# Will this change to a Trainium2 kernel pass its check?

The kernel runs 3 model parts in a row (granite350, mixerl, yuan) on the 8 cores of one Trainium2 chip. It is written with Tile and Bass and kept as a source tree under src/, which a build step joins into one file. The check builds it, runs it in the instruction-level simulator with the race detector on, and compares the outputs with a reference. The source before the change passes.

## The change

~~~diff
--- a/src/common/exchange.py
+++ b/src/common/exchange.py
@@ -15,13 +15,14 @@
         self.send(out, src, repeat="R p f -> S p R f")
     def scatter(self, out, src):
         self.send(out[:], _flat(src[:], 1), rearrange="R p (S f) -> S p R f")
-    def pair(self, out, src):
-        sem = self._next()
-        out, src = (_flat(t, 1) for t in (out, src))
+    def pair(self, *transfers):
+        transfers = [(self._next(), *(_flat(t, 1) for t in each)) for each in transfers]
         for arm in self.tc.SwitchCoreId([mybir.EngineType.Pool], n=128):
             peer = get_cc_xor_peer_info(arm.logical % 128, 1)
-            self.cc.remote_dma(out.bitcast(I32), src.bitcast(I32), remote_sem=sem, pid=peer.peer_pid, routing_id=peer.peer_routing_id, dma_engine_mask=peer.peer_dma_mask)
-        self.cc.wait_inc(sem, bin(peer.peer_dma_mask).count("1"), acquire=[out])
+            for sem, out, src in transfers:
+                self.cc.remote_dma(out.bitcast(I32), src.bitcast(I32), remote_sem=sem, pid=peer.peer_pid, routing_id=peer.peer_routing_id, dma_engine_mask=peer.peer_dma_mask)
+        for sem, out, src in transfers:
+            self.cc.wait_inc(sem, bin(peer.peer_dma_mask).count("1"), acquire=[out])
     def gather(self, out, src):
         sem = self._next()
         for arm in self.tc.SwitchCoreId([mybir.EngineType.Pool], n=128):
--- a/src/granite350/mlp.py
+++ b/src/granite350/mlp.py
@@ -65,17 +65,16 @@
     S.act.mark(nc.scalar.activation(m.part[other, half], bank[other, :], ACT.Copy, scale=C.RESIDUAL))
     S.dve.wait(S.pe, mark)
     S.dve.mark(nc.vector.scalar_tensor_tensor(m.x1[own, half], bank[own, :], C.RESIDUAL, m.x1[own, half], op0=ALU.mult, op1=ALU.add))
-def early(S, nc, k, fills):
+def early(S, nc, k, came):
     m, ar = k.g, k.arena
     ready = [S.dve.mark(nc.vector.tensor_copy(m.xT[0][:, 4 * h : 4 * h + 4, 64:128], m.xr[0][:, 4 * h : 4 * h + 4, :])) for h in range(2)]
-    fills[0]()
+    came()
     factors(S, nc, k)
     S.act.mark(nc.scalar.copy(m.xT[1][:, :, 0:64], m.xr[1][:]))
     S.leave(S.act, m.xT[1], m.xr[1])
     marks = products(S, nc, k, EARLY, "w_gate", ready)
     S.act.wait(S.dve, k.factors_ready)
     gated = gate(S, nc, k, EARLY, marks)
-    fills[1]()
     hid = up(S, nc, k, EARLY, products(S, nc, k, EARLY, "w_up"), gated)
     ready = [flip(S, nc, k, EARLY, n, hid[n], line, copy) for n, (line, copy) in enumerate(((S.act, nc.scalar.copy), (S.dve, nc.vector.tensor_copy)))]
     for n in range(2):
--- a/src/granite350/order.py
+++ b/src/granite350/order.py
@@ -24,17 +24,18 @@
     with k.beats.section("granite_own") as S:
         attention.run(S, nc, k)
         mixout.run(S, nc, k)
-    for out, src in ((g.xr[0], g.xs[0]), (g.xr[1], g.xs[1]), (g.fr, g.fo)):
-        ex.pair(out[:], src[:])
+    ex.pair((g.xr[0][:], g.xs[0][:]))
+    ex.pair((g.xr[1][:], g.xs[1][:]), (g.fr[:], g.fo[:]))
     k.stream.batch("y_in3", sent=(*g.xs, g.fo))
-    def first():
+    def came():
         mixer_fold.scale(S, nc, k)
         S.pool.wait(S.dve, S.dve.n)
         blank(S, nc, k.y.y0)
     with k.beats.section("granite_early") as S:
-        mlp.early(S, nc, k, (first, lambda: fold.scale(S, nc, k, 0)))
-    ex.pair(g.got[mlp.rows(mlp.EARLY, True), :], g.part[mlp.rows(mlp.EARLY, False), :])
+        mlp.early(S, nc, k, came)
+    ex.pair((g.got[mlp.rows(mlp.EARLY, True), :], g.part[mlp.rows(mlp.EARLY, False), :]))
     with k.beats.section("granite_late_gate") as S:
+        fold.scale(S, nc, k, 0)
         mlp.late_gate(S, nc, k)
     fold.section(k, 0, 1, scaled=True)
 
--- a/src/mixerl/channels.py
+++ b/src/mixerl/channels.py
@@ -4,20 +4,15 @@
 from src.mixerl import config as C
 from src.yuan import fold as yuan_fold
 NORM_BANKS = (6, 7, 0)
-def factors(S, nc, k):
-    m, c = k.m, k.consts
-    for j in range(C.TILES):
-        last = nc.vector.bn_aggr(m.small[:, 16 * j : 16 * j + 2], m.x2full[:, :, 384 + 12 * j : 396 + 12 * j].bitcast(F32))
-    came = S.dve.mark(last)
-    S.pe.wait(S.dve, came)
-    warm.keep(S, nc, k, 5, 12)
+def factor(S, nc, k, j):
+    stats = k.m.small[:, 16 * j : 16 * j + 2]
+    came = S.dve.mark(nc.vector.bn_aggr(stats, k.m.x2full[j][:, :, 128:140].bitcast(F32)))
     S.pool.wait(S.dve, came)
-    var = m.small[:, 0 : 16 * C.TILES].rearrange("p (j s) -> p j s", s=16)[:, :, 1]
-    S.dve.wait(S.pool, norms.rsqrt(S, nc, var, var, 1.0, C.EPS, c.half[:].broadcast_to((128, C.TILES))))
-def apply(S, nc, k, j):
+    return came, norms.rsqrt(S, nc, stats[:, 1:2], stats[:, 1:2], 1.0, C.EPS, k.consts.half[:])
+def norm(S, nc, k, j, powered):
     m = k.m
-    src = m.x2full[:, :, 128 * j : 128 * j + 128]
-    return S.dve.mark(norms.apply(nc, m.hj[j][:].rearrange("p (c f) -> p c f", c=8), src, m.small[:, 16 * j : 16 * j + 2]))
+    S.dve.wait(S.pool, powered)
+    return S.dve.mark(norms.apply(nc, m.hj[j][:].rearrange("p (c f) -> p c f", c=8), m.x2full[j][:, :, 0:128], m.small[:, 16 * j : 16 * j + 2]))
 def turn(S, nc, k, j, normed):
     m, c = k.m, k.consts
     S.pe.wait(S.dve, normed)
@@ -57,10 +52,15 @@
     m, c, ar = k.m, k.consts, k.arena
     k.hT_ready = {}
     scaled = yuan_fold.scale(S, nc, k, 3)
-    factors(S, nc, k)
+    powered = []
     for j in C.FIRST:
-        turn(S, nc, k, j, apply(S, nc, k, j))
-    normed = apply(S, nc, k, 2)
+        came, power = factor(S, nc, k, j)
+        powered.append(power)
+        S.pe.wait(S.dve, came)
+        warm.keep(S, nc, k, 5, 6)
+    for j in C.FIRST:
+        turn(S, nc, k, j, norm(S, nc, k, j, powered[j]))
+    normed = norm(S, nc, k, 2, factor(S, nc, k, 2)[1])
     S.dve.wait(S.act, scaled)
     yuan_fold.add(S, nc, k, 3)
     up(S, nc, k, C.FIRST)
@@ -71,8 +71,7 @@
     k.gelu_done = []
     S.leave(S.pe, m.hT, c.ident, c.zeros, k.stream.tiles["m_up"], *ar.pairs[0:2], *m.hj)
     S.leave(S.act, m.hT, m.gc, m.b_up, *ar.pairs[0:2])
-    S.leave(S.dve, m.x2full, m.hT, m.small, *ar.pairs[0:2], *m.hj)
-    S.leave(S.pool, m.small, c.half)
+    S.leave(S.dve, *m.x2full, m.hT, m.small, *ar.pairs[0:2], *m.hj)
 def last(S, nc, k):
     m, ar = k.m, k.arena
     k.hT_ready = {j: (S.act, 0) for j in C.LAST}
--- a/src/mixerl/order.py
+++ b/src/mixerl/order.py
@@ -20,7 +20,8 @@
     k.stream.batch("m_down", sent=(m.hn, g.y0))
     with section("mixer_tokens") as S:
         tokens.run(S, nc, k)
-    ex.gather_rows(m.x2full, m.x2b)
+    for out, src in zip(m.x2full, m.x2b):
+        ex.gather_rows(out, src)
     yuan_fold.section(k, 1, 2)
     with section("granite_late_down") as S:
         mlp.late_down(S, nc, k)
@@ -29,9 +30,9 @@
         yuan_hidden.pad_weights(S, nc, k)
         for i in (6, 7):
             yuan_fold.diagonals(S, nc, k, i)
-    ex.pair(g.got[mlp.rows(mlp.LATE, True), :], g.part[mlp.rows(mlp.LATE, False), :])
+    ex.pair((g.got[mlp.rows(mlp.LATE, True), :], g.part[mlp.rows(mlp.LATE, False), :]))
     warm.waiting(k, 5, 12)
-    k.stream.batch("y_in6", sent=(m.x2b,))
+    k.stream.batch("y_in6", sent=m.x2b)
     with section("mixer_channels") as S:
         channels.first(S, nc, k)
     for j in C.FIRST:
--- a/src/mixerl/plan.py
+++ b/src/mixerl/plan.py
@@ -11,7 +11,7 @@
         hj=[at("kT", f"hj{i}", [128, 1024], at=2048 * i) for i in range(3)],
         hT=at("qT", "hT", [128, 8, 384], wide=True),
         gc=at("vx", "gc", [128, 4, 384]),
-        x2b=at("vx", "x2b", [128, 420], at=3072),
+        x2b=[at(cell, f"x2b{j}", [128, 140], at=a) for j, (cell, a) in enumerate((("xo", 1056), ("part", 1536), ("hT", 0)))],
         part=[at("rope_b", "part0", [128, 8, 128]), at("rope_b", "part1", [128, 8, 128], at=2048), at("hT", "part2", [128, 8, 128])],
         gt=at("mixT", "gt", [128, 4, 128]),
         h=at("mixT", "h", [128, 3, 128], at=1024),
@@ -21,7 +21,7 @@
         b_up=at("small2", "b_up", [128, 4], F32, 256),
         xt=recv(8192, "xt", [128, 3, 128]),
         ht=recv(8960, "ht", [128, 3, 128]),
-        x2full=recv(9728, "x2full", [128, 8, 420]),
+        x2full=[recv(9728 + 2240 * j, f"x2full{j}", [128, 8, 140]) for j in range(3)],
         got=[recv(16448 + 2048 * j, f"got{j}", [128, 8, 128]) for j in range(3)],
         y1=[recv(22592, "y1a", [128, 8, 2, 128]), recv(26688, "y1b", [128, 8, 128])],
     )
--- a/src/mixerl/tokens.py
+++ b/src/mixerl/tokens.py
@@ -20,12 +20,10 @@
             last = nc.tensor.matmul(places[j], lhsT=down[:, i, 128 * j : 128 * j + 128], rhs=m.gt[:, i, :], start=i == 0 and j < 2, stop=i == 3 and j != 1)
     S.dve.wait(S.pe, S.pe.mark(last))
     for j in range(3):
-        last = nc.vector.scalar_tensor_tensor(m.x2b[:, 128 * j : 128 * j + 128], places[j], k.b_td[:, j : j + 1], m.xt[:, j, :], op0=ALU.add, op1=ALU.add)
-    S.dve.settle(last)
-    for j in range(3):
-        last = nc.vector.bn_stats(m.x2b[:, 384 + 12 * j : 396 + 12 * j].bitcast(F32), m.x2b[:, 128 * j : 128 * j + 128])
-    S.dve.mark(last)
-    S.leave(S.dve, m.x2b)
+        x2b = m.x2b[j]
+        S.dve.settle(nc.vector.scalar_tensor_tensor(x2b[:, 0:128], places[j], k.b_td[:, j : j + 1], m.xt[:, j, :], op0=ALU.add, op1=ALU.add))
+        S.dve.mark(nc.vector.bn_stats(x2b[:, 128:140].bitcast(F32), x2b[:, 0:128]))
+        S.leave(S.dve, x2b)
     for j in range(3):
         last = nc.vector.scalar_tensor_tensor(m.x2[:, j, :], places[j], k.b_td[:, j : j + 1], m.xt[:, j, :], op0=ALU.add, op1=ALU.add)
     S.dve.settle(last)
--- a/src/setup.py
+++ b/src/setup.py
@@ -40,7 +40,7 @@
     k.beats = Beats(tc)
     k.sems = {n: tc.alloc_semaphore(f"in_{n}") for n in ("x", "cos", "sin", "gains", "late", "rows", *k.rows)}
     g, m, y = k.g, k.m, k.y
-    buffers = [g.kall, g.vall, *g.xr, g.fr, g.got, m.xt, m.ht, m.x2full, *m.got, *m.y1, *y.got, y.y0, *y.y2]
+    buffers = [g.kall, g.vall, *g.xr, g.fr, g.got, m.xt, m.ht, *m.x2full, *m.got, *m.y1, *y.got, y.y0, *y.y2]
     stack.enter_context(tc.manual_schedule())
     k.ex = Exchange(tc, stack, buffers, 26)
     return k
~~~

## Review

The diff splits x2full and x2b into three tiles each, moves x2b into the cells xo, part and hT, and lets pair carry several transfers. Which lines of src name x2b, x2full, the pair call, the semaphore count of Exchange or the cells xo, part and hT?

~~~text
$ grep -rnE 'x2b|x2full|\.pair\(|Exchange|_next|"xo"|"part"|"hT"|"vx"|settle|wait_inc' src
src/common/section.py:8:    def settle(self, inst):
src/common/consts.py:32:        p.settle(g.memset(self.ident[:], 0.0))
src/common/consts.py:34:        p.settle(g.memset(self.half[:], -0.5))
src/common/consts.py:39:        p.settle(g.memset(edge, 0.0))
src/common/consts.py:40:        p.settle(g.affine_select(out=edge, in_=edge, compare_op=ALU.is_ge, fill=self.big, base=7, pattern=[[-1, 264]], channel_multiplier=8))
src/common/consts.py:41:        return p.settle(g.tensor_copy(self.ahead[96:128], self.edge[96:128, bass.ds(7 - pid, 256)]))
src/common/consts.py:47:        done = S.dve.settle(nc.vector.tensor_copy(self.cols[:, 32 : 32 + n], out))
src/common/exchange.py:4:class Exchange:
src/common/exchange.py:9:        sem = self._next()
src/common/exchange.py:11:        self.cc.wait_inc(sem, inc, acquire=[out])
src/common/exchange.py:19:        sem = self._next()
src/common/exchange.py:24:        self.cc.wait_inc(sem, bin(peer.peer_dma_mask).count("1"), acquire=[out])
src/common/exchange.py:26:        sem = self._next()
src/common/exchange.py:35:                self.cc.wait_inc(sem, sum(bin(m).count("1") for m in masks), acquire=[out])
src/common/exchange.py:36:    def _next(self):
src/common/norms.py:5:    S.pool.settle(nc.gpsimd.tensor_scalar(out, in_, scale, eps, op0=ALU.mult, op1=ALU.add))
src/common/norms.py:15:    S.dve.settle(last)
src/results.py:4:        S.pool.settle(nc.gpsimd.memset(t[:], 0.0))
src/setup.py:4:from src.common.exchange import Exchange
src/setup.py:43:    buffers = [g.kall, g.vall, *g.xr, g.fr, g.got, m.xt, m.ht, m.x2full, *m.got, *m.y1, *y.got, y.y0, *y.y2]
src/setup.py:45:    k.ex = Exchange(tc, stack, buffers, 26)
src/granite350/query.py:18:        S.dve.settle(rope.products(nc, k, ar.bank(3 + kv)[:, 0:256], a, b))
src/granite350/probs.py:53:    S.dve.settle(nc.vector.reciprocal(inv, out[:, :, 64]))
src/granite350/mlp.py:12:    S.dve.settle(nc.vector.tensor_copy(small[:, 8:10], k.r2.broadcast_to((128, 2))))
src/granite350/mlp.py:108:        k.y0_ready.append((line, line.settle(eng.tensor_tensor(m.y0[own, half], m.got[own, half], m.x1[own, half], op=ALU.add))))
src/granite350/order.py:28:        ex.pair(out[:], src[:])
src/granite350/order.py:36:    ex.pair(g.got[mlp.rows(mlp.EARLY, True), :], g.part[mlp.rows(mlp.EARLY, False), :])
src/granite350/front.py:26:    S.dve.settle(nc.vector.tensor_copy(rows[:, 0].rearrange("p (j g i) -> p j g i", j=2, g=4), one))
src/granite350/front.py:34:    S.dve.settle(nc.vector.tensor_copy(c.cols[:, 0:16], c.gains[0][:]))
src/granite350/front.py:62:    S.dve.settle(rope.products(nc, k, ar.bank(2)[:, 0:256], a, b))
src/granite350/front.py:67:    S.dve.settle(nc.vector.tensor_copy(rows, c.ahead[96:128].unsqueeze(1).broadcast_to((32, 16, 256))))
src/granite350/plan.py:11:        hT=at("hT", "hT", [128, 8, 128]),
src/granite350/plan.py:17:        vx=at("vx", "vx", [128, 8, 4, 65]),
src/granite350/plan.py:30:        xs=[at(cell, f"xs{e}", [128, 8, 64]) for e, cell in enumerate(("xo", "part"))],
src/granite350/plan.py:32:        xT=[at("hT", "xT0", [128, 8, 128]), at("qT", "xT1", [128, 8, 128], at=2048)],
src/granite350/plan.py:39:        part=at("xs", "part", [128, 1024]),
src/granite350/keys.py:11:    S.dve.settle(nc.vector.tensor_copy(flat(m.kT, q), bank[0:64, :]))
src/granite350/keys.py:16:    second = S.pool.settle(nc.gpsimd.tensor_copy(flat(m.kTp, r), flat(m.kT, r)[:, 0:768]))
src/mixerl/tokens.py:6:        t = S.dve.settle(nc.vector.tensor_tensor(m.h[:], src[:], vec[:].unsqueeze(1).broadcast_to((128, 3, 128)), op=op))
src/mixerl/tokens.py:23:        last = nc.vector.scalar_tensor_tensor(m.x2b[:, 128 * j : 128 * j + 128], places[j], k.b_td[:, j : j + 1], m.xt[:, j, :], op0=ALU.add, op1=ALU.add)
(63 lines in all)
~~~

The grep put the class Exchange and its semaphore counter _next in src/common/exchange.py, and showed Exchange(tc, stack, buffers, 26) in src/setup.py:45. Each tile of x2full now takes a gather of its own. How does _next hand out semaphores, and what does gather_rows do with its destination and its count?

~~~text
$ cat -n src/common/exchange.py | sed -n '1,60p'
1	from concourse import mybir
2	from concourse.replica_groups import get_cc_xor_peer_info
3	from src.common.types import ALL, I32
4	class Exchange:
5	    def __init__(self, tc, stack, buffers, count):
6	        self.tc, self.k = tc, 0
7	        self.cc = stack.enter_context(tc.collective(replica_groups=ALL, shared_outs=[b[:] for b in buffers], sems=count))
8	    def send(self, out, src, **pattern):
9	        sem = self._next()
10	        inc = self.cc.remote_dma_broadcast_einops(out, src, remote_sem=sem, **pattern)
11	        self.cc.wait_inc(sem, inc, acquire=[out])
12	    def gather_rows(self, out, src):
13	        src = src[:].bitcast(I32)
14	        out, src = (_flat(t, n) for t, n in ((out[:].bitcast(I32), 2), (src, 1)))
15	        self.send(out, src, repeat="R p f -> S p R f")
16	    def scatter(self, out, src):
17	        self.send(out[:], _flat(src[:], 1), rearrange="R p (S f) -> S p R f")
18	    def pair(self, out, src):
19	        sem = self._next()
20	        out, src = (_flat(t, 1) for t in (out, src))
21	        for arm in self.tc.SwitchCoreId([mybir.EngineType.Pool], n=128):
22	            peer = get_cc_xor_peer_info(arm.logical % 128, 1)
23	            self.cc.remote_dma(out.bitcast(I32), src.bitcast(I32), remote_sem=sem, pid=peer.peer_pid, routing_id=peer.peer_routing_id, dma_engine_mask=peer.peer_dma_mask)
24	        self.cc.wait_inc(sem, bin(peer.peer_dma_mask).count("1"), acquire=[out])
25	    def gather(self, out, src):
26	        sem = self._next()
27	        for arm in self.tc.SwitchCoreId([mybir.EngineType.Pool], n=128):
28	            core = arm.logical % 128
29	            rank = core % 8
30	            if rank:
31	                peer = get_cc_xor_peer_info(core, rank)
32	                self.cc.remote_dma(out[:, rank - 1, :], src, remote_sem=sem, pid=peer.peer_pid, routing_id=peer.peer_routing_id, dma_engine_mask=peer.peer_dma_mask)
33	            else:
34	                masks = [get_cc_xor_peer_info(core + r, r).peer_dma_mask for r in range(1, 8)]
35	                self.cc.wait_inc(sem, sum(bin(m).count("1") for m in masks), acquire=[out])
36	    def _next(self):
37	        self.k += 1
38	        return self.cc.sems[self.k - 1]
39	def _flat(ap, dims):
40	    names = "abcd"[: len(ap.shape) - 1]
41	    kept, merged = names[: dims - 1], names[dims - 1 :]
42	    return ap.rearrange(f"p {' '.join(names)} -> p {' '.join(kept)} ({' '.join(merged)})") if len(merged) > 1 else ap
~~~

exchange.py:36-38 takes cc.sems in turn, one per transfer, and gather_rows sends through one semaphore with one wait for its own destination. The changed loop sends three gathers where one went before. Which lines make exchanges, whose total with two more must stay within the 26 of src/setup.py:45?

~~~text
$ grep -rnE 'ex\.(pair|gather|gather_rows|scatter|send)\b|ex = |k\.ex\b|\bex\b' src
src/setup.py:45:    k.ex = Exchange(tc, stack, buffers, 26)
src/granite350/order.py:6:    nc, g, c, ex = k.nc, k.g, k.consts, k.ex
src/granite350/order.py:21:        ex.send(out[:], src[:], **rows_to_all)
src/granite350/order.py:28:        ex.pair(out[:], src[:])
src/granite350/order.py:36:    ex.pair(g.got[mlp.rows(mlp.EARLY, True), :], g.part[mlp.rows(mlp.EARLY, False), :])
src/mixerl/order.py:9:    nc, g, m, ex, section = k.nc, k.g, k.m, k.ex, k.beats.section
src/mixerl/order.py:14:    ex.send(m.ht[:], m.hn[0:EARLY, :], **own)
src/mixerl/order.py:15:    ex.send(m.xt[:], g.y0[0:EARLY, :], **own)
src/mixerl/order.py:23:    ex.gather_rows(m.x2full, m.x2b)
src/mixerl/order.py:32:    ex.pair(g.got[mlp.rows(mlp.LATE, True), :], g.part[mlp.rows(mlp.LATE, False), :])
src/mixerl/order.py:38:        ex.scatter(m.got[j], m.part[j])
src/mixerl/order.py:48:    ex.gather_rows(m.y1[0], m.y1o[0])
src/mixerl/order.py:52:    ex.scatter(m.got[2], m.part[2])
src/yuan/order.py:5:    nc, m, y, ex, section = k.nc, k.m, k.y, k.ex, k.beats.section
src/yuan/order.py:13:    ex.gather(y.y0[:], k.g.y0[:])
src/yuan/order.py:18:        ex.scatter(y.got[i], y.part[i])
src/yuan/order.py:20:            ex.gather_rows(m.y1[1], m.y1o[1])
src/yuan/order.py:24:        ex.gather(y.y2[i][:], y.out[i][:])
~~~

The list shows exchanges in three order files, some inside loops, so the total is not yet known. In mixerl/order.py, what stands between writes of x2b, its gathers and the sections that reuse its new cells, and in which loop does line 38 run?

~~~text
$ cat -n src/mixerl/order.py | sed -n '1,56p'
1	from src.common import warm
2	from src.granite350 import mlp
3	from src.granite350.config import EARLY
4	from src.mixerl import channels, hand, output, tokens
5	from src.mixerl import config as C
6	from src.yuan import fold as yuan_fold
7	from src.yuan import hidden as yuan_hidden
8	def run(k):
9	    nc, g, m, ex, section = k.nc, k.g, k.m, k.ex, k.beats.section
10	    own = dict(rearrange="R (j i) (S f) -> S (i R) j f", sizes={"i": 16})
11	    with section("mixer_hand") as S:
12	        mlp.output(S, nc, k, mlp.EARLY)
13	        hand.run(S, nc, k)
14	    ex.send(m.ht[:], m.hn[0:EARLY, :], **own)
15	    ex.send(m.xt[:], g.y0[0:EARLY, :], **own)
16	    with section("granite_late_up") as S:
17	        mlp.late_up(S, nc, k)
18	        S.pool.mark(nc.gpsimd.tensor_copy(k.consts.ident32[:], k.consts.ident[:]))
19	        S.leave(S.pool, k.consts.ident, k.consts.ident32)
20	    k.stream.batch("m_down", sent=(m.hn, g.y0))
21	    with section("mixer_tokens") as S:
22	        tokens.run(S, nc, k)
23	    ex.gather_rows(m.x2full, m.x2b)
24	    yuan_fold.section(k, 1, 2)
25	    with section("granite_late_down") as S:
26	        mlp.late_down(S, nc, k)
27	    yuan_fold.section(k, 2, 3)
28	    with section("yuan_pad") as S:
29	        yuan_hidden.pad_weights(S, nc, k)
30	        for i in (6, 7):
31	            yuan_fold.diagonals(S, nc, k, i)
32	    ex.pair(g.got[mlp.rows(mlp.LATE, True), :], g.part[mlp.rows(mlp.LATE, False), :])
33	    warm.waiting(k, 5, 12)
34	    k.stream.batch("y_in6", sent=(m.x2b,))
35	    with section("mixer_channels") as S:
36	        channels.first(S, nc, k)
37	    for j in C.FIRST:
38	        ex.scatter(m.got[j], m.part[j])
39	    k.stream.batch("y_in7", sent=m.part[0:2])
40	    with section("mixer_last") as S:
41	        scaled = yuan_fold.scale(S, nc, k, 4)
42	        channels.last(S, nc, k)
43	        mlp.output(S, nc, k, mlp.LATE)
44	        S.dve.wait(S.act, scaled)
45	        yuan_fold.add(S, nc, k, 4)
46	    with section("mixer_output") as S:
47	        output.first(S, nc, k)
48	    ex.gather_rows(m.y1[0], m.y1o[0])
49	    k.stream.batch("y_down2", sent=m.y1o[0:1])
50	    with section("mixer_down2") as S:
51	        channels.down(S, nc, k, 2)
52	    ex.scatter(m.got[2], m.part[2])
53	    with section("yuan_fold5") as S:
54	        yuan_fold.run(S, nc, k, (5,))
55	        yuan_fold.on_pe(S, nc, k, 6, (0, 1, 2), S.act, nc.scalar.copy)
56	        yuan_fold.on_pe(S, nc, k, 7, (3, 6, 7), S.dve, nc.vector.tensor_copy)
~~~

From the same list of exchanges, src/yuan/order.py holds lines 13, 18, 20 and 24. Which of them run in loops, which bears on whether 26 semaphores still suffice for the two more gathers?

~~~text
$ cat -n src/yuan/order.py | sed -n '1,30p'
1	from src.mixerl import output as mixer_output
2	from src.yuan import config as C
3	from src.yuan import hidden, norm, output
4	def run(k):
5	    nc, m, y, ex, section = k.nc, k.m, k.y, k.ex, k.beats.section
6	    with section("yuan_hidden") as S:
7	        norm.turn(S, nc, k)
8	        hidden.run(S, nc, k)
9	        S.pe.wait(S.dve, k.hid_done[3])
10	        mixer_output.last(S, nc, k, bank=0)
11	        for h in range(2):
12	            hidden.down(S, nc, k, 0, h, first=True)
13	    ex.gather(y.y0[:], k.g.y0[:])
14	    for i, (t, h) in enumerate(C.UNITS):
15	        if t:
16	            with section(f"yuan_down{h}") as S:
17	                hidden.down(S, nc, k, t, h)
18	        ex.scatter(y.got[i], y.part[i])
19	        if i == 1:
20	            ex.gather_rows(m.y1[1], m.y1o[1])
21	    for i in range(len(C.UNITS)):
22	        with section(f"yuan_output{i}") as S:
23	            output.run(S, nc, k, i)
24	        ex.gather(y.y2[i][:], y.out[i][:])
~~~

Yuan makes gathers and scatters over C.UNITS, whose length is not printed yet. New hazards: x2b tiles in xo, part and hT may meet live tiles, part2 shares hT at 0, and semaphores may run out. In granite350/plan.py, named by the first grep, which tiles lie in those three cells and how large are they?

~~~text
$ cat -n src/granite350/plan.py | sed -n '1,60p'
1	from types import SimpleNamespace
2	from src.common.arena import RECV
3	from src.common.types import BF, F32
4	ORDER = "(h p k) -> p h k"
5	def tensors(ar):
6	    def at(cell, name, shape, dtype=BF, at=0):
7	        return ar.cell(cell, "g_" + name, shape, dtype, at)
8	    return SimpleNamespace(
9	        x=at("x", "x", [128, 1024]),
10	        y0=at("y0", "y0", [128, 1024]),
11	        hT=at("hT", "hT", [128, 8, 128]),
12	        rope_a=at("rope_a", "rope_a", [128, 1024], F32),
13	        rope_b=at("rope_b", "rope_b", [128, 1024], F32),
14	        kr=at("kr", "kr", [128, 256]),
15	        v=at("v", "v", [128, 256]),
16	        qr=at("qr", "qr", [128, 1024]),
17	        vx=at("vx", "vx", [128, 8, 4, 65]),
18	        kT=at("kT", "kT", [128, 4, 8, 128]),
19	        kTp=ar.place("g_kTp", [128, 4, 6, 128], BF, RECV + 36928),
20	        qT=at("qT", "qT", [128, 4, 8, 4, 16]),
21	        p=[at("p", f"p{i}", [128, 512], at=1024 * i) for i in range(4)],
22	        mixT=at("mixT", "mixT", [128, 2, 4, 128]),
23	        mixN=at("mixN", "mixN", [128, 2, 4, 2, 64]),
24	        small=at("small", "small", [128, 64], F32),
25	        mrow=at("small", "mrow", [128, 16], at=256),
26	        junk0=at("mixT", "junk0", [128, 1024]),
27	        x1=at("rope_a", "x1", [128, 1024], F32),
28	        hidT=at("rope_b", "hidT", [128, 4, 4, 128]),
29	        x1b=at("qr", "x1b", [128, 1024]),
30	        xs=[at(cell, f"xs{e}", [128, 8, 64]) for e, cell in enumerate(("xo", "part"))],
31	        xr=[ar.place(f"g_xr{e}", [128, 8, 64], BF, RECV + 28736 + 1024 * e) for e in range(2)],
32	        xT=[at("hT", "xT0", [128, 8, 128]), at("qT", "xT1", [128, 8, 128], at=2048)],
33	        got=ar.place("g_got", [128, 1024], BF, RECV),
34	        fr=ar.place("g_fr", [128, 1], F32, RECV + 30784),
35	        fo=at("small2", "fo", [128, 1], F32, 448),
36	        sg=[at("p", f"sg{i}", [128, 512], F32, 2048 * i) for i in range(2)],
37	        hid=[at("mixN", f"hid{i}", [128, 512], at=1024 * i) for i in range(2)],
38	        junk=at("qT", "junk", [128, 1024]),
39	        part=at("xs", "part", [128, 1024]),
40	        kall=ar.place("g_kall", [128, 8, 256], BF, RECV),
41	        vall=ar.place("g_vall", [128, 8, 256], BF, RECV + 4096),
42	    )
43	def tile(x, t):
44	    return x.rearrange("p (h c k) -> p h k c", h=2, k=4)[:, t // 4, t % 4, :]
45	def loads(stream, w):
46	    def rows(name, h, cols=slice(0, 1024)):
47	        return w[name].rearrange("(h p k) n -> p h k n", h=2, k=4)[:, h, :, cols]
48	    def narrow(name):
49	        part = (w[name].rearrange("(h p k) n -> p h (k n)", h=2, k=4), lambda t: t[:].rearrange("p (h k) n -> p h (k n)", h=2))
50	        stream.add(name, [128, 8, 256], [part])
51	    def queries(n):
52	        parts = [(rows("w_q", h, slice(512 * n, 512 * n + 512)), lambda t, h=h: t[:, 4 * h : 4 * h + 4, :]) for h in range(2)]
53	        stream.add(f"w_q{n}", [128, 8, 512], parts)
54	    narrow("w_k")
55	    queries(0)
56	    narrow("w_v")
57	    queries(1)
58	    wo = w["w_o"].rearrange("(kp kv g e) n -> kp kv e g n", kp=2, kv=2, g=4)
59	    for kp in range(2):
60	        stream.add(f"w_o{kp}", [128, 4, 1024], [(wo[kp, kv], lambda t, kv=kv: t[64 * kv : 64 * kv + 64]) for kv in range(2)])
~~~

granite350/plan.py puts xs0 at 0 of xo and xs1 at 0 of part, 128 by 8 by 64 each, and hT and xT0 at 0 of hT; g.part lies in cell xs, not in part. Which lines set the sizes of the cells, and which line defines FIRST?

~~~text
$ grep -rnE 'def (cell|place|_place|at|tensors|recv)\b|at\("(xo|part|hT|small2)"|\(cell,|"(xo|part)"|\b(xo|part|hT|mrow)=|UNITS =|FIRST|LAST|xT\[|x2b|RECV =|shared|CELLS|\.hT\b|\bxo\b' src
src/common/arena.py:5:CELLS = dict(
src/common/arena.py:6:    x=2048, y0=2048, hT=2048, rope_a=4096, rope_b=4096, kr=512, v=512, qr=2048, vx=4160, kT=8192, qT=4096, p=4096,
src/common/arena.py:7:    mixT=2048, mixN=2048, small=512, small2=512, xs=2080, xo=2080, part=2048,
src/common/arena.py:15:        for name, size in CELLS.items():
src/common/arena.py:20:    def place(self, name, shape, dtype, offset):
src/common/arena.py:22:    def cell(self, cell, name, shape, dtype, at=0, wide=False):
src/common/stream.py:23:    def place(self, n):
src/common/exchange.py:7:        self.cc = stack.enter_context(tc.collective(replica_groups=ALL, shared_outs=[b[:] for b in buffers], sems=count))
src/granite350/query.py:16:        S.dve.wait(S.pe, accumulate(S, nc, ar.bank(3 + kv)[:, 0:256], [(m.hT[:, i, :], w_q[:, i, cols]) for i in range(8)]))
src/granite350/query.py:21:    S.dve.wait(S.pe, accumulate(S, nc, ar.bank(5)[:, 0:256], [(m.hT[:, i, :], w_v[:, i, :]) for i in range(8)]))
src/granite350/query.py:25:    S.leave(S.pe, m.hT, m.qr, c.ident, c.zeros, *ar.pairs, w_q, w_v)
src/granite350/query.py:26:    S.leave(S.dve, m.hT, m.rope_a, m.rope_b, m.qr, m.qT, m.small, k.cos, k.sin, *ar.pairs)
src/granite350/query.py:36:    return accumulate(S, nc, k.arena.bank(bank), [(k.g.hT[:, i, :], wq[:, i, :]) for i in range(8)])
src/granite350/mlp.py:20:    x, marks = k.g.xT[e], []
src/granite350/mlp.py:70:    ready = [S.dve.mark(nc.vector.tensor_copy(m.xT[0][:, 4 * h : 4 * h + 4, 64:128], m.xr[0][:, 4 * h : 4 * h + 4, :])) for h in range(2)]
src/granite350/mlp.py:73:    S.act.mark(nc.scalar.copy(m.xT[1][:, :, 0:64], m.xr[1][:]))
src/granite350/mlp.py:74:    S.leave(S.act, m.xT[1], m.xr[1])
src/granite350/mlp.py:84:    S.leave(S.dve, m.xT[0], m.xr[0], m.x1, m.hidT, *m.hid, *m.sg, m.small, *ar.pairs)
src/granite350/front.py:52:        flipped.append(S.dve.mark(nc.vector.tensor_tensor(m.hT[:, 4 * h : 4 * h + 4, :], src, gain, op=ALU.mult)))
src/granite350/front.py:57:        done = accumulate(S, nc, ar.bank(2)[:, 0:256], [(m.hT[:, i, :], w[:, i, :]) for i in range(4 * h, 4 * h + 4)], first=h == 0, last=h == 1)
src/granite350/mixout.py:19:            last = nc.tensor.matmul(ar.bank(4 + n), lhsT=m.mixT[:, kp, g, :], rhs=wo[:, g, 512 * n : 512 * n + 512], start=kp + g == 0, stop=kp == 1 and g == 3)
src/granite350/mixout.py:54:    nc.scalar.copy(m.xT[0][:, :, 0:64], m.xs[0][:])
src/granite350/mixout.py:61:    S.act.mark(nc.scalar.copy(m.xT[1][:, :, 64:128], m.xs[1][:]))
src/granite350/plan.py:5:def tensors(ar):
src/granite350/plan.py:6:    def at(cell, name, shape, dtype=BF, at=0):
src/granite350/plan.py:7:        return ar.cell(cell, "g_" + name, shape, dtype, at)
src/granite350/plan.py:11:        hT=at("hT", "hT", [128, 8, 128]),
src/granite350/plan.py:25:        mrow=at("small", "mrow", [128, 16], at=256),
src/granite350/plan.py:30:        xs=[at(cell, f"xs{e}", [128, 8, 64]) for e, cell in enumerate(("xo", "part"))],
src/granite350/plan.py:32:        xT=[at("hT", "xT0", [128, 8, 128]), at("qT", "xT1", [128, 8, 128], at=2048)],
src/granite350/plan.py:35:        fo=at("small2", "fo", [128, 1], F32, 448),
src/granite350/plan.py:39:        part=at("xs", "part", [128, 1024]),
src/granite350/attention.py:27:    S.leave(S.pe, m.hT, k.stream.tiles["w_q1"], m.kall, m.kT, m.kTp, m.qT, m.mrow, m.vx, m.qr, m.mixN, c.ident, c.zeros, *m.p)
src/granite350/attention.py:50:        out = m.mixT[:, kp].rearrange("p g (j i) -> p g j i", j=8)[:, :, 4 * half : 4 * half + 4, :]
src/build.py:181:    def place(name):
src/mixerl/tokens.py:23:        last = nc.vector.scalar_tensor_tensor(m.x2b[:, 128 * j : 128 * j + 128], places[j], k.b_td[:, j : j + 1], m.xt[:, j, :], op0=ALU.add, op1=ALU.add)
src/mixerl/tokens.py:26:        last = nc.vector.bn_stats(m.x2b[:, 384 + 12 * j : 396 + 12 * j].bitcast(F32), m.x2b[:, 128 * j : 128 * j + 128])
src/mixerl/tokens.py:28:    S.leave(S.dve, m.x2b)
src/mixerl/config.py:5:FIRST, LAST = (0, 1), (2,)
src/mixerl/order.py:23:    ex.gather_rows(m.x2full, m.x2b)
(71 lines in all)
~~~

arena.py:6-7 gives xo 2080, part 2048 and hT 2048, and mixerl/config.py:5 gives FIRST two entries; UNITS was not shown, nor was the list complete. The diff's own hunk puts x2b0 at 1056 of xo, x2b1 at 1536 of part and x2b2 at 0 of hT. Which mixer tiles lie there too?

~~~text
$ cat -n src/mixerl/plan.py | sed -n '1,48p'
1	from types import SimpleNamespace
2	from src.common.arena import RECV
3	from src.common.types import BF, F32
4	def tensors(ar):
5	    def at(cell, name, shape, dtype=BF, at=0, wide=False):
6	        return ar.cell(cell, "m_" + name, shape, dtype, at, wide)
7	    def recv(at, name, shape):
8	        return ar.place("m_" + name, shape, BF, RECV + at)
9	    return SimpleNamespace(
10	        hn=at("x", "hn", [128, 1024]),
11	        hj=[at("kT", f"hj{i}", [128, 1024], at=2048 * i) for i in range(3)],
12	        hT=at("qT", "hT", [128, 8, 384], wide=True),
13	        gc=at("vx", "gc", [128, 4, 384]),
14	        x2b=at("vx", "x2b", [128, 420], at=3072),
15	        part=[at("rope_b", "part0", [128, 8, 128]), at("rope_b", "part1", [128, 8, 128], at=2048), at("hT", "part2", [128, 8, 128])],
16	        gt=at("mixT", "gt", [128, 4, 128]),
17	        h=at("mixT", "h", [128, 3, 128], at=1024),
18	        x2=at("part", "x2", [128, 3, 128], F32),
19	        y1o=[at("kr", "y1o0", [128, 2, 128]), at("v", "y1o1", [128, 128])],
20	        small=at("small2", "small", [128, 64], F32),
21	        b_up=at("small2", "b_up", [128, 4], F32, 256),
22	        xt=recv(8192, "xt", [128, 3, 128]),
23	        ht=recv(8960, "ht", [128, 3, 128]),
24	        x2full=recv(9728, "x2full", [128, 8, 420]),
25	        got=[recv(16448 + 2048 * j, f"got{j}", [128, 8, 128]) for j in range(3)],
26	        y1=[recv(22592, "y1a", [128, 8, 2, 128]), recv(26688, "y1b", [128, 8, 128])],
27	    )
28	def loads(stream, w, *names):
29	    tok = [
30	        (w["w_tu0"].rearrange("(k p) n -> p k n", p=128), lambda t: t[:, 0:1536].rearrange("p (k n) -> p k n", k=3)),
31	        (w["w_td0"].rearrange("(k p) n -> p k n", p=128), lambda t: t[:, 1536:3072].rearrange("p (k n) -> p k n", k=4)),
32	    ]
33	    every = {
34	        "m_tok": ([128, 3072], tok),
35	        "m_up": ([128, 8, 512], [(w["w_c0up"].rearrange("(p k) n -> p k n", p=128), lambda t: t[:])]),
36	        "m_down": ([128, 4, 1024], [(w["w_c0down"].rearrange("(k p) n -> p k n", p=128), lambda t: t[:])]),
37	    }
38	    for name in names:
39	        stream.add(name, *every[name])
~~~

mixerl/plan.py shows x2 of 3 by 128 F32 in part, thus bytes 0 to 1536, and part2 at 0 of hT; no mixer tile lies in xo. The old exchanges number 16 plus two per unit. How are the units made up, and which yuan tiles lie in xo, part and hT?

~~~text
$ grep -rnE 'UNITS|cell|at\(|"(xo|part|hT)"|\.leave\(S\.pool|rsqrt|\.half' src/yuan
src/yuan/norm.py:19:    k.r_ready = norms.rsqrt(S, nc, m.small[:, 2:4], m.small[:, 0:2], 1 / C.HALF, C.EPS, c.half[:].broadcast_to((128, 2)))
src/yuan/norm.py:34:    S.leave(S.pool, m.small, c.half)
src/yuan/config.py:5:UNITS = [(t, h) for t in range(TILES) for h in range(2)]
src/yuan/output.py:6:    reduce.run(S, nc, c.ident, ar.bank(6 + i % 2)[:, 0:128], [m.got[i][:, q, :] for q in range(8)], own[:, C.UNITS[i][0], :], m.out[i][:])
src/yuan/order.py:14:    for i, (t, h) in enumerate(C.UNITS):
src/yuan/order.py:21:    for i in range(len(C.UNITS)):
src/yuan/plan.py:6:    def at(cell, name, shape, dtype=BF, at=0):
src/yuan/plan.py:7:        return ar.cell(cell, "y_" + name, shape, dtype, at)
src/yuan/plan.py:11:        yT=at("rope_b", "yT", [128, 8, 256]),
src/yuan/plan.py:12:        rt=at("qr", "rt", [128, 2, 128], F32),
src/yuan/plan.py:13:        rb=at("qr", "rb", [128, 256], F32, 1024),
src/yuan/plan.py:14:        junk=[at("xs", "junk0", [128, 1024]), at("xo", "junk1", [128, 1024])],
src/yuan/plan.py:15:        hid=at("vx", "hid", [128, 6, 256]),
src/yuan/plan.py:16:        tg=[at("mixT", f"tg{i}", [128, 256], F32, 1024 * i) for i in range(2)],
src/yuan/plan.py:17:        tu=[at("mixN", f"tu{i}", [128, 256], F32, 1024 * i) for i in range(2)],
src/yuan/plan.py:18:        sg=[at("x", f"sg{i}", [128, 256], F32, 1024 * i) for i in range(2)],
src/yuan/plan.py:19:        part=[at("kT", f"part{i}", [128, 1024], at=2048 * i) for i in range(4)],
src/yuan/plan.py:20:        out=[at("vx", f"out{i}", [128, 128], at=3072 + 256 * i) for i in range(4)],
src/yuan/plan.py:21:        small=at("small", "small", [128, 8], F32),
src/yuan/plan.py:22:        diag=[at("qr", "diag0", [128, 2, 128]), at("part", "diag1", [128, 2, 128], at=1536)],
src/yuan/fold.py:22:    S.leave(S.pool, k.y.diag[i % 2], ident, k.consts.cols)
src/yuan/hidden.py:66:    S.leave(S.pool, w)
src/yuan/hidden.py:69:    S.leave(S.pool, k.y.hid)
~~~

Units come in pairs (t, h), and xo holds only yuan junk1 in this list beside the tiles read. The decisive hit: y diag1 is 128 by 2 by 128 at 1536 of part, the start of x2b1, and yuan_pad makes diagonals 6 and 7 before y_in6 names x2b as sent. Which lines of arena, section and stream bear on such reuse?

~~~text
$ grep -rnE 'leave|sent|release|retire|acquire|alloc|sched|def (batch|cell|place|wait|mark|settle|section|__exit__|__enter__|_)|depend|with_|tile\(|after|free|overlap|reuse|last_|\.tiles|yield' src/common
src/common/warm.py:8:    S.leave(S.pe, c.ident, c.zeros, k.arena.pairs[bank // 2])
src/common/warm.py:9:def waiting(k, bank, count):
src/common/section.py:2:    def __init__(self, eng, sem):
src/common/section.py:4:    def mark(self, inst):
src/common/section.py:8:    def settle(self, inst):
src/common/section.py:11:    def wait(self, line, n):
src/common/section.py:16:    def __init__(self, tc, sems, name):
src/common/section.py:20:    def __enter__(self):
src/common/section.py:24:    def __exit__(self, *exc):
src/common/section.py:29:    def leave(self, line, *tensors):
src/common/section.py:33:    def __init__(self, tc):
src/common/section.py:35:        self.sets = [[tc.alloc_semaphore(f"{e}{i}") for e in ("pe", "act", "dve", "pool")] for i in range(2)]
src/common/section.py:36:    def section(self, name):
src/common/arena.py:10:    def __init__(self, nc, stack):
src/common/arena.py:19:        self.pairs = [nc.alloc_psum_tensor(f"pair{i}", [128, 1024], F32) for i in range(4)]
src/common/arena.py:20:    def place(self, name, shape, dtype, offset):
src/common/arena.py:21:        return self.nc.alloc_sbuf_tensor_at(name, list(shape), dtype, offset=self.base + offset)
src/common/arena.py:22:    def cell(self, cell, name, shape, dtype, at=0, wide=False):
src/common/arena.py:32:    def __init__(self, arena, start, end):
src/common/arena.py:34:    def __call__(self, name, shape, dtype, size):
src/common/stream.py:5:    def __init__(self, arena, tc):
src/common/stream.py:7:        self.sems = [tc.alloc_semaphore(f"ring{i}") for i in range(RINGS)]
src/common/stream.py:8:        self.plan, self.tiles = [], {}
src/common/stream.py:11:    def batch(self, *items, sent=()):
src/common/stream.py:15:            if sent:
src/common/stream.py:16:                self.nc.sync.clobber_nop([self.nc.sync.lower_ap(b[:]) for b in sent])
src/common/stream.py:21:                    done.setdefault((sem, 16 * len(copies)), []).extend([tile[:], *(b[:] for b in sent)])
src/common/stream.py:22:                    sent = ()
src/common/stream.py:23:    def place(self, n):
src/common/stream.py:25:        if name not in self.tiles:
src/common/stream.py:26:            self.tiles[name] = self.arena.place(name, shape, BF, SLOT * slot)
src/common/stream.py:27:        return self.tiles[name]
src/common/stream.py:28:    def _upto(self, last):
src/common/stream.py:33:            yield self.nc.sync, tile, self.sems[self.n % RINGS], [(part(tile), src) for src, part in parts]
src/common/consts.py:4:    def __init__(self, region, big):
src/common/consts.py:26:            yield dst.rearrange("p (h k) -> p h k", h=2) if len(src.shape) == 3 else dst, src
src/common/consts.py:29:            yield self.raw[a:b, :], src.rearrange("(k p) -> k p", p=128)
src/common/consts.py:35:        S.leave(p, self.ident, self.half)
src/common/consts.py:48:        S.leave(S.pe, self.raw)
src/common/consts.py:49:        S.leave(S.dve, self.gains[1])
(46 lines in all)
~~~

Tensors sit at fixed addresses (arena.py:21), and stream.py:16 issues clobber_nop on SP over the sent tiles, then lists them in the done entry of stream.py:21; ordering inside sections was not shown. The batch y_in6 clobbers x2b1 after yuan_pad. Where does the library name clobber_nop, which may count as a write that makes the bytes of diag1 unwritten?

~~~text
$ grep -rnE clobber lib/concourse
(library or docs, not printed)
~~~

The library hit on clobber_nop is the stub at bass_primitives_rust.pyi:180; it did not show whether clobber_nop unwrites bytes. That stays open. The nearer hazard is Pool writing diag1 at 1536 of part in yuan_pad while the gather sent at mixerl/order.py:23 may still read x2b1. Does section.py leave waits across sections to Tile, or does it need a declaration?

~~~text
$ cat -n src/common/section.py | sed -n '1,44p'
1	class Line:
2	    def __init__(self, eng, sem):
3	        self.eng, self.sem, self.n, self.met = eng, sem, 0, {}
4	    def mark(self, inst):
5	        inst.then_inc(self.sem, 1)
6	        self.n += 1
7	        return self.n
8	    def settle(self, inst):
9	        self.wait(self, self.mark(inst))
10	        return self.n
11	    def wait(self, line, n):
12	        if n > self.met.get(line, 0):
13	            self.eng.wait_ge(line.sem, n)
14	            self.met[line] = n
15	class Section:
16	    def __init__(self, tc, sems, name):
17	        self.tc, self.name, self.done = tc, name, {}
18	        nc = tc.nc
19	        self.pe, self.act, self.dve, self.pool = (Line(e, s) for e, s in zip((nc.tensor, nc.scalar, nc.vector, nc.gpsimd), sems))
20	    def __enter__(self):
21	        self.body = self.tc.tile_critical(name=self.name, done=self.done)
22	        self.body.__enter__()
23	        return self
24	    def __exit__(self, *exc):
25	        for line in (self.pe, self.act, self.dve, self.pool):
26	            if line.n:
27	                self.done.setdefault((line.sem, line.n), [])
28	        return self.body.__exit__(*exc)
29	    def leave(self, line, *tensors):
30	        if line.n:
31	            self.done.setdefault((line.sem, line.n), []).extend(t[:] for t in tensors)
32	class Beats:
33	    def __init__(self, tc):
34	        self.tc, self.k = tc, 0
35	        self.sets = [[tc.alloc_semaphore(f"{e}{i}") for e in ("pe", "act", "dve", "pool")] for i in range(2)]
36	    def section(self, name):
37	        self.k += 1
38	        return Section(self.tc, self.sets[self.k % 2], name)
~~~

section.py opens each section as a tile_critical and passes leave lists as done; cross-section waits are likely Tile's. It did not show whether Tile waits for the sends before diag1 is written, so that hazard stays open, as does clobber_nop on x2b1 afterwards. Does the check of the changed kernel pass with these two open points?

## Verdict

1. The change sends x2b as three gathers, moves its tiles to xo, part and hT, groups two pair transfers and takes the factors per tile.
2. Receive memory: three x2full tiles of 8*140*2 = 2240 bytes from 9728 end at 16448, where got0 begins (mixerl/plan.py:25). This point is closed.
3. Counts: exchange.py:36-38 gives each transfer its own semaphore. The exchanges in the three order files number 16 plus two per unit; yuan/plan.py:19-20 has four parts and outs, so 24 before and likely 26 now. TILES was not printed.
4. Cells: x2 fills part 0 to 3*128*4 = 1536, so x2b1 (1536 to 1816) clears it. part2 reuses hT after the y_in6 batch. xs0 ends at 1024 in xo, below 1056.
5. Factors: each norm waits for the Pool power of its tile before DVE applies it. The dropped Pool leave of small is covered by the DVE leave after these waits; that of c.half stays open, with no later writer seen.
6. Greatest risk: diag1 (yuan/plan.py:22) starts at 1536 of part; yuan_pad makes it after the gathers, and y_in6 clobbers x2b1 before yuan_fold5. Tile likely orders the write after the send. g.y0 is clobbered by m_down and gathered whole later, so clobber_nop likely keeps bytes. Both points remain open, weighed as likely harmless.

Forecast: passes.

## The check

~~~text
tile_stack_granite350_mixerl_yuan.py: 42 modules, 1464 lines
Relative error of output 0 in the simulator: 1.542e-03
Relative error of output 1 in the simulator: 3.785e-03
Relative error of output 2 in the simulator: 4.882e-03
1 passed
~~~

## What the pass rests on

The changed kernel passed, with the largest relative error printed 4.882e-03, so diag1 and the counts did no harm in that run. From the channels hunk of the diff, the wait of DVE for Pool in norm guards the factors of every tile. Which waits stand between the Pool power and the DVE read in channels.py as changed?

~~~text
$ cat -n src/mixerl/channels.py | sed -n '1,76p'
1	from src.common import norms, transpose, warm
2	from src.common.matmul import accumulate
3	from src.common.types import ACT, BF, F32
4	from src.mixerl import config as C
5	from src.yuan import fold as yuan_fold
6	NORM_BANKS = (6, 7, 0)
7	def factor(S, nc, k, j):
8	    stats = k.m.small[:, 16 * j : 16 * j + 2]
9	    came = S.dve.mark(nc.vector.bn_aggr(stats, k.m.x2full[j][:, :, 128:140].bitcast(F32)))
10	    S.pool.wait(S.dve, came)
11	    return came, norms.rsqrt(S, nc, stats[:, 1:2], stats[:, 1:2], 1.0, C.EPS, k.consts.half[:])
12	def norm(S, nc, k, j, powered):
13	    m = k.m
14	    S.dve.wait(S.pool, powered)
15	    return S.dve.mark(norms.apply(nc, m.hj[j][:].rearrange("p (c f) -> p c f", c=8), m.x2full[j][:, :, 0:128], m.small[:, 16 * j : 16 * j + 2]))
16	def turn(S, nc, k, j, normed):
17	    m, c = k.m, k.consts
18	    S.pe.wait(S.dve, normed)
19	    out = k.arena.bank(NORM_BANKS[j]).bitcast(BF)
20	    cols = m.hj[j][:].rearrange("p (q i) -> p i q", i=8)
21	    t = transpose.blocks(S, nc, c.ident, [out[:, 128 * i : 128 * i + 128] for i in range(8)], [cols[:, i, :] for i in range(8)])
22	    line, copy = ((S.act, nc.scalar.copy), (S.dve, nc.vector.tensor_copy))[j > 0]
23	    line.wait(S.pe, t)
24	    k.hT_ready[j] = (line, line.mark(copy(m.hT[:, :, 128 * j : 128 * j + 128], out.rearrange("p (i t) -> p i t", i=8))))
25	def up(S, nc, k, group):
26	    m, ar = k.m, k.arena
27	    w = k.stream.tiles["m_up"]
28	    for j in group:
29	        S.pe.wait(*k.hT_ready[j])
30	    cols = slice(128 * group[0], 128 * group[-1] + 128)
31	    k.gelu_done = []
32	    for n in range(4):
33	        out = ar.bank(n)[:, 0 : 128 * len(group)]
34	        t = accumulate(S, nc, out, [(w[:, i, 128 * n : 128 * n + 128], m.hT[:, i, cols]) for i in range(8)])
35	        S.act.wait(S.pe, t)
36	        k.gelu_done.append(S.act.mark(nc.scalar.activation(m.gc[:, n, cols], out, ACT.Gelu_apprx_tanh, bias=m.b_up[:, n : n + 1])))
37	def down(S, nc, k, j):
38	    m, ar = k.m, k.arena
39	    w = k.stream.tiles["m_down"]
40	    for mark in k.gelu_done:
41	        S.pe.wait(S.act, mark)
42	    for n in range(2):
43	        out = ar.bank(4 + 2 * (j % 2) + n)
44	        t = accumulate(S, nc, out, [(m.gc[:, q, 128 * j : 128 * j + 128], w[:, q, 512 * n : 512 * n + 512]) for q in range(4)])
45	        line, copy = ((S.act, nc.scalar.copy), (S.dve, nc.vector.tensor_copy))[n]
46	        line.wait(S.pe, t)
47	        line.mark(copy(m.part[j][:, 4 * n : 4 * n + 4, :], out.rearrange("p (c f) -> p c f", c=4)))
48	    S.leave(S.pe, m.gc, w, ar.pairs[2 + j % 2])
49	    S.leave(S.act, m.part[j], ar.pairs[2 + j % 2])
50	    S.leave(S.dve, m.part[j], ar.pairs[2 + j % 2])
51	def first(S, nc, k):
52	    m, c, ar = k.m, k.consts, k.arena
53	    k.hT_ready = {}
54	    scaled = yuan_fold.scale(S, nc, k, 3)
55	    powered = []
56	    for j in C.FIRST:
57	        came, power = factor(S, nc, k, j)
58	        powered.append(power)
59	        S.pe.wait(S.dve, came)
60	        warm.keep(S, nc, k, 5, 6)
61	    for j in C.FIRST:
62	        turn(S, nc, k, j, norm(S, nc, k, j, powered[j]))
63	    normed = norm(S, nc, k, 2, factor(S, nc, k, 2)[1])
64	    S.dve.wait(S.act, scaled)
65	    yuan_fold.add(S, nc, k, 3)
66	    up(S, nc, k, C.FIRST)
67	    S.pe.wait(S.act, k.gelu_done[0])
68	    turn(S, nc, k, 2, normed)
69	    for j in C.FIRST:
70	        down(S, nc, k, j)
71	    k.gelu_done = []
72	    S.leave(S.pe, m.hT, c.ident, c.zeros, k.stream.tiles["m_up"], *ar.pairs[0:2], *m.hj)
73	    S.leave(S.act, m.hT, m.gc, m.b_up, *ar.pairs[0:2])
74	    S.leave(S.dve, *m.x2full, m.hT, m.small, *ar.pairs[0:2], *m.hj)
75	def last(S, nc, k):
76	    m, ar = k.m, k.arena
~~~

In channels.py line 14 is the one wait of DVE on Pool on these lines; line 59 makes PE wait for DVE, not for Pool, and DVE marks its bn_aggr at line 9, before line 15. The imports point to src/common/norms.py. On which engines do rsqrt and apply write and read the variance?

~~~text
$ cat -n src/common/norms.py | sed -n '1,20p'
1	from src.common.types import ACT, ALU
2	def square_sum(S, nc, junk, src, out):
3	    return S.act.mark(nc.scalar.activation(junk, src, ACT.Square, accum_out=out))
4	def power(S, nc, out, in_, scale, eps, half):
5	    S.pool.settle(nc.gpsimd.tensor_scalar(out, in_, scale, eps, op0=ALU.mult, op1=ALU.add))
6	    return nc.gpsimd.tensor_tensor(out, out, half, op=ALU.pow)
7	def rsqrt(S, nc, out, in_, scale, eps, half):
8	    return S.pool.mark(power(S, nc, out, in_, scale, eps, half))
9	def mean_var(S, nc, src, stats, ready=()):
10	    for i in range(2):
11	        if ready:
12	            S.dve.wait(*ready[i])
13	        half = src[:, 512 * i : 512 * i + 512] if len(src.shape) == 2 else src[:, 4 * i : 4 * i + 4]
14	        last = nc.vector.bn_stats(stats[:, 6 * i : 6 * i + 6], half)
15	    S.dve.settle(last)
16	    return S.dve.mark(nc.vector.bn_aggr(stats[:, 12:14], stats[:, 0:12].rearrange("p (a b) -> p a b", b=6)))
17	def apply(nc, out, src, stats):
18	    return nc.vector.tensor_scalar(out, src, stats[:, 0:1], stats[:, 1:2], op0=ALU.subtract, op1=ALU.mult)
19	def layernorm(S, nc, out, src, stats, eps, half, ready=()):
20	    S.pool.wait(S.dve, mean_var(S, nc, src, stats, ready))
~~~

norms.py:5-8 runs the scaling and the power on gpsimd, in place on the variance, and norms.py:17-18 reads that column on vector. Between them stands channels.py:14. With that line gone, does the race detector report Pool and DVE on the variance column of m.small?

The wait at src/mixerl/channels.py:14 makes DVE stand until Pool has written the inverse root of the variance into m.small in place (norms.py:5-8). Without it, the tensor_scalar of norms.py:18 reads column 1 of the statistics of a tile while Pool may still be computing it. DVE knows only its own bn_aggr mark, and the PE wait at line 59 concerns another engine. The kernel should fail as a data race between the Pool write and the DVE read of m.small.

~~~diff
--- a/src/mixerl/channels.py
+++ b/src/mixerl/channels.py
@@ -11,7 +11,6 @@
     return came, norms.rsqrt(S, nc, stats[:, 1:2], stats[:, 1:2], 1.0, C.EPS, k.consts.half[:])
 def norm(S, nc, k, j, powered):
     m = k.m
-    S.dve.wait(S.pool, powered)
     return S.dve.mark(norms.apply(nc, m.hj[j][:].rearrange("p (c f) -> p c f", c=8), m.x2full[j][:, :, 0:128], m.small[:, 16 * j : 16 * j + 2]))
 def turn(S, nc, k, j, normed):
     m, c = k.m, k.consts
~~~

data race: the simulator's race detector should raise a RaceCondition on m.small (m_small) in section mixer_channels, between the Pool instructions of norms.py:5-6 and the DVE tensor_scalar of norms.py:18.

~~~text
tile_stack_granite350_mixerl_yuan.py: 42 modules, 1463 lines
E   concourse.bass_interp.WorkerRaceCondition: Worker process crashed during simulation: 2 (exit code 1), 4 (exit code 1), 5 (exit code 1), 6 (exit code 1), 7 (exit code 1)
E   Worker 2 raised bass_rust.RaceCondition: Single-core race (core 1)
E   READ(timed_kernel/m_small_152) without proper synchronization with prior op WRITE(timed_kernel/m_small_152) which is DVE instruction #113, but this READ is only synchronized with DVE instructions through #111.
E   Prior Instruction I-2114 : DVE BNStatsAggregate wait:S[DMAHOSTGEN1_88]>=48 out=[dt.float32@timed_kernel/m_small_152_set:[[64, 128], [1, 2]]] in=[dt.float32@timed_kernel/m_x2full0_156_set+64:[[560, 128], [70, 8], [1, 6]]]  update:S[dve1]++1 layer=timed_kernel
E   Current Instruction I-2138 : DVE TensorScalarPtr out=[dt.bfloat16@timed_kernel/m_hj0_136_set:[[1024, 128], [1, 1024]]] in=[dt.bfloat16@timed_kernel/m_x2full0_156_set:[[1120, 128], [140, 8], [1, 128]], dt.float32@timed_kernel/m_small_152_set:[[64, 128], [1, 1]], dt.float32@timed_kernel/m_small_152_set+1:[[64, 128], [1, 1]]] op0=AluOpType.subtract reverse0=False op1=AluOpType.mult reverse1=False apply_transpose=False is_tensor_scalar_addr=False is_scalar_tensor_tensor=False is_tensor_tensor_scan=False negate_second_output=False  update:S[dve1]++1 layer=timed_kernel
E   Prior WRITE AP: PhysicalAccessPattern(ap=[[64, 128], [1, 2]], offset=0, dtype=dt.float32, dynamic_ap_info=None, memref='timed_kernel/m_small_152', memsetref='timed_kernel/m_small_152_set', shape_register=None, bass_ap=None)
E   Current READ AP: PhysicalAccessPattern(ap=[[64, 128], [1, 1]], offset=0, dtype=dt.float32, dynamic_ap_info=None, memref='timed_kernel/m_small_152', memsetref='timed_kernel/m_small_152_set', shape_register=None, bass_ap=None)
E   Shadow view of prior WRITE:975
E   Shadow view of current READ:980
E   Prior Instruction Traceback:
E     File "test_sim_stack_granite350_mixerl_yuan.py", line 1161, in test_tile_stack_granite350_mixerl_yuan
E       _rtest()
E     File "test_sim_stack_granite350_mixerl_yuan.py", line 867, in test_tile_stack_granite350_mixerl_yuan
E       _ret = tile_stack_granite350_mixerl_yuan_kernel(tc, ins, outs)
E     File "src/main.py:11, in tile_stack_granite350_mixerl_yuan_kernel
E       schedule__run(tc, ins, outs)
E     File "src/schedule.py:10, in schedule__run
E       mixerl_order__run(k)
E     File "src/mixerl/order.py:37, in mixerl_order__run
E       mixerl_channels__first(S, nc, k)
E     File "src/mixerl/channels.py:56, in mixerl_channels__first
E       came, power = mixerl_channels__factor(S, nc, k, j)
E     File "src/mixerl/channels.py:9, in mixerl_channels__factor
E       came = S.dve.mark(nc.vector.bn_aggr(stats, k.m.x2full[j][:, :, 128:140].bitcast(common_types__F32)))
E   Current Instruction Traceback:
E     File "test_sim_stack_granite350_mixerl_yuan.py", line 1161, in test_tile_stack_granite350_mixerl_yuan
E       _rtest()
E     File "test_sim_stack_granite350_mixerl_yuan.py", line 867, in test_tile_stack_granite350_mixerl_yuan
E       _ret = tile_stack_granite350_mixerl_yuan_kernel(tc, ins, outs)
E     File "src/main.py:11, in tile_stack_granite350_mixerl_yuan_kernel
E       schedule__run(tc, ins, outs)
E     File "src/schedule.py:10, in schedule__run
E       mixerl_order__run(k)
E     File "src/mixerl/order.py:37, in mixerl_order__run
E       mixerl_channels__first(S, nc, k)
E     File "src/mixerl/channels.py:61, in mixerl_channels__first
E       mixerl_channels__turn(S, nc, k, j, mixerl_channels__norm(S, nc, k, j, powered[j]))
E     File "src/mixerl/channels.py:14, in mixerl_channels__norm
E       return S.dve.mark(common_norms__apply(nc, m.hj[j][:].rearrange("p (c f) -> p c f", c=8), m.x2full[j][:, :, 0:128], m.small[:, 16 * j : 16 * j + 2]))
E     File "src/common/norms.py:18, in common_norms__apply
E       return nc.vector.tensor_scalar(out, src, stats[:, 0:1], stats[:, 1:2], op0=common_types__ALU.subtract, op1=common_types__ALU.mult)
E   caused by RuntimeError: in instruction I-2138: OpDebugInfo(OpDebugInfoData { op_name: None, tensorizer_id: None, filename: Some("tile_stack_granite350_mixerl_yuan.py"), lineno: Some(723), bass_funcname: Some("common_norms__apply"), kernel_name: Some("test_tile_stack_granite350_mixerl_yuan:timed_kernel"), 
E   (The other workers' errors are in this exception's `raised`, and on stderr.)
1 failed
~~~

## Why

In src/mixerl/channels.py as changed, bn_aggr on DVE writes the statistics into m.small (line 9), Pool waits for that mark (line 10) and powers the variance (line 11), and DVE waits for Pool's mark (line 14) before norms.apply reads both columns. With line 14 the check passed; without it worker 2 raised RaceCondition on m.small. The runs do not isolate x2b's new cells, the overlap with diag1 or the semaphore count.

The try slipped where it held that DVE knows its bn_aggr mark and so named Pool's write: the printed prior write is that bn_aggr (#113), and DVE's read of m.small was synchronized with DVE only through #111.

In both passing versions DVE waited for a Pool mark set after Pool's wait for bn_aggr; with that wait removed from the changed version, DVE's read of its bn_aggr result raced.

Read before the verdict: src/common/exchange.py:1-60, src/mixerl/order.py:1-56, src/yuan/order.py:1-30, src/granite350/plan.py:1-60, src/mixerl/plan.py:1-48, src/common/section.py:1-44.
